# Will this change to a Trainium2 kernel pass its check?

The kernel runs 3 model parts in a row (eva02, sana, gemma270) on the 8 cores of one Trainium2 chip. It is written with Tile and Bass and kept as a source tree under src/, which a build step joins into one file. The check builds it, runs it in the instruction-level simulator with the race detector on, and compares the outputs with a reference. The source before the change passes.

## The change

~~~diff
--- a/src/gemma270/layer.py
+++ b/src/gemma270/layer.py
@@ -26,8 +26,10 @@
     pairs = env.arena.pairs
     with env.lanes.section("g_mlp") as s:
         n = mlp.norm(env, s, t)
-        mlp.down(env, s, t, mlp.gate_up(env, s, t, n))
-        s.uses(*(t[x] for x in "x2_all r_all r_m h_n h2_g ge hid_g part".split()), *pairs[1:3])
+        x = mlp.split(env, s, t)
+        s.hold(s.dve, mlp.down(env, s, t, mlp.gate_up(env, s, t, n)), t["part"])
+        mlp.residual_rows(env, s, t, x)
+        s.uses(*(t[x] for x in "x2_all r_all r_m h_n h2_g ge hid_g x_hi x2_r".split()), *pairs[1:])
         s.reads(env.vec_a.cols, env.consts.half, env.consts.small)
     ex.to_first("parts", lambda rank: t["parts"][:, rank, :], t["part"][:])
     for _ in ex.on_first("parts", t["parts"][:, 1:8, :]):
@@ -36,7 +38,7 @@
     pairs = env.arena.pairs
     with env.lanes.section("g_final") as s:
         mlp.final(env, s, t)
-        s.uses(*(t[x] for x in "parts part y_sum sq r_m h_n x2_all out_T out_g".split()), *pairs[2:])
+        s.uses(*(t[x] for x in "parts part sq r_m r_f y_g x2_r out_g".split()), *pairs[1:3])
         s.reads(env.vec_a.cols, env.consts.half, env.consts.small)
     env.nc.sync.dma_start(out=out[:, :], in_=t["out_g"][0:16, :])
 
--- a/src/gemma270/mlp.py
+++ b/src/gemma270/mlp.py
@@ -1,8 +1,7 @@
 from src.common.linear import accumulate
-from src.common.ops import ADD, FN, MULT
-from src.gemma270.config import DIMS
+from src.common.ops import ADD, FN, MULT, SUB
+from src.gemma270.config import DIMS, EPS
 from src.gemma270.project import bc
-from src.gemma270.rms import rstd
 def norm(env, s, t):
     nc, v = env.nc, env.vec_a
     touch(env, s, t)
@@ -48,29 +47,48 @@
     env.stream.give(s, load, p)
     s.dve.wait(s.pe, p)
     return s.dve.sig(nc.vector.tensor_copy(t["part"][:], ar.bank(5)[:, 0:80]))
+ROWS = ((0, 0, 4), (1, 4, 5))
+def to_rows(env, src, bank, last=True, first=True):
+    for i, a, b in ROWS:
+        for k in range(a, b):
+            out = env.arena.bank(bank + i)[0:16, (k - a) * 128:(k - a) * 128 + 128]
+            v = env.nc.tensor.matmul(out, src[:, k, :], env.consts.ident, start=first and k == a, stop=last and k == b - 1)
+    return v
+def residual_rows(env, s, t, p):
+    nc, ar = env.nc, env.arena
+    s.pe.wait(s.dve, p)
+    to_rows(env, t["x_hi"][:, 0], 6, last=False)
+    p = s.pe.sig(to_rows(env, t["x_hi"][:, 1], 6, first=False))
+    for lane, (i, a, b) in zip((s.act, s.dve), ROWS):
+        lane.wait(s.pe, p)
+        dst, src = t["x2_r"][0:16, a * 128:b * 128], ar.bank(6 + i)[0:16, 0:(b - a) * 128]
+        lane.sig(nc.scalar.copy(dst, src) if lane is s.act else nc.vector.tensor_copy(dst, src))
+def split(env, s, t):
+    nc, xs = env.nc, t["x2_all"][:].rearrange("p r (k b) -> p k r b", k=5)
+    hi, lo = (t["x_hi"][:, i].rearrange("p k (r b) -> p k r b", b=2) for i in range(2))
+    n = s.dve.sig(nc.vector.tensor_copy(hi, xs))
+    s.dve.wait(s.dve, n)
+    return s.dve.sig(nc.vector.tensor_tensor(out=lo, in0=xs, in1=hi, op=SUB))
 def final(env, s, t):
-    nc, ar, v, y = env.nc, env.arena, env.vec_a, t["y_sum"]
-    s.pe.sig(nc.tensor.matmul(ar.bank(6)[:, 0:16], env.consts.ident, env.consts.half[:, 1, 0:16], start=True, stop=True))
+    nc, ar, v = env.nc, env.arena, env.vec_a
+    s.pe.sig(nc.tensor.matmul(ar.bank(4)[:, 0:16], env.consts.ident, env.consts.half[:, 1, 0:16], start=True, stop=True))
     s.act.wait(s.act, s.act.sig(nc.scalar.copy(t["r_m"][0:1, 0:1], env.consts.small[0:1, 0:1])))
-    p = s.pe.sig(accumulate(nc, s, ar.bank(7)[:, 0:80], [(env.consts.ident, t["parts"][:, r, :] if r else t["part"][:]) for r in range(8)]))
+    ps = ar.bank(5)[:, 0:80]
+    p = s.pe.sig(accumulate(nc, s, ps, [(env.consts.ident, t["parts"][:, r, :] if r else t["part"][:]) for r in range(8)]))
     s.act.wait(s.pe, p)
-    n = s.act.sig(nc.scalar.activation(out=t["sq"][:], in_=ar.bank(7)[:, 0:80], func=FN.Square))
+    n = s.act.sig(nc.scalar.activation(out=t["sq"][:], in_=ps, func=FN.Square))
+    s.pe.wait(s.act, n)
     sq = t["sq"][:].rearrange("p (k c) -> p k c", k=5)
-    r = rstd(env, s, [sq[:, k] for k in range(5)], 6, t["r_m"][:], DIMS, (s.act, n))
+    rows = ar.bank(4)[0:16, 32:33]
+    s.act.wait(s.pe, s.pe.sig(accumulate(nc, s, rows, [(sq[:, k], env.consts.ones[:, 0:1]) for k in range(5)])))
+    r = s.act.sig(nc.scalar.activation(out=t["r_f"][0:16, :], in_=rows, func=FN.Abs_reciprocal_sqrt, scale=1.0 / DIMS, bias=env.consts.eps[EPS][0:16, :]))
     g = v.cols[:, v.col["g_g_m2"]:v.col["g_g_m2"] + 5].unsqueeze(2)
-    yg = t["h_n"][:].rearrange("p (k c) -> p k c", k=5)
     s.dve.wait(s.act, n)
-    n = s.dve.sig(nc.vector.tensor_tensor(out=yg, in0=ar.bank(7)[:, 0:80].rearrange("p (k c) -> p k c", k=5), in1=bc(g, [128, 5, 16]), op=MULT))
-    s.dve.wait(s.dve, n)
-    s.dve.wait(*r)
-    n = s.dve.sig(nc.vector.tensor_tensor(out=y[:], in0=yg, in1=bc(t["r_m"][:].unsqueeze(1), [128, 5, 16]), op=MULT))
-    s.dve.wait(s.dve, n)
-    out, xs = t["out_T"][:].rearrange("p k (r b) -> p k r b", b=2), t["x2_all"][:].rearrange("p r (k b) -> p k r b", k=5)
-    s.pe.wait(s.dve, s.dve.sig(nc.vector.tensor_tensor(out=out, in0=y[:].rearrange("p k (r b) -> p k r b", b=2), in1=xs, op=ADD)))
-    for bank, a, b, lane in ((5, 0, 3, s.dve), (6, 3, 5, s.act)):
-        for k in range(a, b):
-            x = nc.tensor.transpose(ar.bank16(bank)[0:16, (k - a) * 128:(k - a) * 128 + 128], t["out_T"][:, k, :], env.consts.ident)
-        lane.wait(s.pe, s.pe.sig(x))
-        dst, src = t["out_g"][0:16, a * 128:b * 128], ar.bank16(bank)[0:16, 0:(b - a) * 128]
-        lane.sig(nc.scalar.copy(dst, src) if lane is s.act else nc.vector.tensor_copy(dst, src))
+    n = s.dve.sig(nc.vector.tensor_tensor(out=t["y_g"][:], in0=ps.rearrange("p (k c) -> p k c", k=5), in1=bc(g, [128, 5, 16]), op=MULT))
+    s.pe.wait(s.dve, n)
+    s.dve.wait(s.pe, s.pe.sig(to_rows(env, t["y_g"][:], 2)))
+    s.dve.wait(s.act, r)
+    for i, a, b in ROWS:
+        cols = slice(a * 128, b * 128)
+        s.dve.sig(nc.vector.scalar_tensor_tensor(out=t["out_g"][0:16, cols], in0=ar.bank(2 + i)[0:16, 0:(b - a) * 128], scalar=t["r_f"][0:16, :], in1=t["x2_r"][0:16, cols], op0=MULT, op1=ADD))
 
--- a/src/gemma270/plan.py
+++ b/src/gemma270/plan.py
@@ -8,8 +8,8 @@
     ("p_T", [128, 2, 18, 4], BF16), ("sums", [128, 8], F32), ("mix_g", [128, 4, 2, 2], BF16), ("r_o", [128, 2], F32),
     ("x2_g", [128, 5, 2], F32), ("sq2", [128, 10], BF16), ("r2_g", [128, 2], F32), ("r_m", [128, 16], F32),
     ("h_n", [128, 80], F32), ("h2_g", [128, 5, 16], BF16), ("ge", [128, 2, 16], F32), ("hid_g", [128, 2, 16], BF16),
-    ("part", [128, 80], BF16), ("y_sum", [128, 5, 16], F32), ("out_T", [128, 5, 16], BF16),
-    ("out_g", [128, 640], BF16),
+    ("part", [128, 80], BF16), ("x_hi", [128, 2, 5, 16], BF16), ("y_g", [128, 5, 16], BF16), ("r_f", [128, 1], F32),
+    ("x2_r", [128, 640], F32), ("out_g", [128, 640], BF16),
 ]
 def plan():
     out = {f"KT{b}": ([128, 2, 2176], BF16, "cache", 17408 + 8704 * b) for b in range(2)} | {"V": ([128, 2, 17, 256], BF16, "cache", 0),
~~~

## Review

The diff removes y_sum and out_T from the tile list of src/gemma270/plan.py and adds x_hi, y_g, r_f and x2_r. This look asks how plan() turns that list into offsets, and which bytes the new tiles take and share.

~~~text
$ cat -n src/gemma270/plan.py | sed -n '1,60p'
1	from src.common.ops import BF16, F32
2	SMALL = [
3	    ("turn_c", [128, 2, 5, 2], F32), ("mask", [128, 8], BF16), ("k_new", [128, 2, 128], BF16), ("hand", [128, 8, 5, 2], BF16), ("sq", [128, 80], BF16), ("r_x", [128, 2], F32), ("e_x", [128, 2], F32), ("r_d", [128, 2], F32), ("r_v", [128, 1], F32),
4	    ("h", [128, 5, 2], BF16), ("tmp", [128, 10], F32), ("sq_qk", [128, 20], BF16), ("r_qk", [128, 10], F32),
5	    ("qk_n", [128, 5, 2, 2], F32), ("qk_u", [128, 5, 2, 2], F32), ("qk_w", [128, 5, 2, 2], F32), ("q_T", [128, 4, 2, 2], BF16),
6	    ("v_new", [128, 256], BF16), ("m_part", [128, 8], BF16),
7	    ("m_one", [128, 1], BF16), ("s_sub", [128, 144], F32),
8	    ("p_T", [128, 2, 18, 4], BF16), ("sums", [128, 8], F32), ("mix_g", [128, 4, 2, 2], BF16), ("r_o", [128, 2], F32),
9	    ("x2_g", [128, 5, 2], F32), ("sq2", [128, 10], BF16), ("r2_g", [128, 2], F32), ("r_m", [128, 16], F32),
10	    ("h_n", [128, 80], F32), ("h2_g", [128, 5, 16], BF16), ("ge", [128, 2, 16], F32), ("hid_g", [128, 2, 16], BF16),
11	    ("part", [128, 80], BF16), ("y_sum", [128, 5, 16], F32), ("out_T", [128, 5, 16], BF16),
12	    ("out_g", [128, 640], BF16),
13	]
14	def plan():
15	    out = {f"KT{b}": ([128, 2, 2176], BF16, "cache", 17408 + 8704 * b) for b in range(2)} | {"V": ([128, 2, 17, 256], BF16, "cache", 0),
16	           "x_in": ([128, 8, 10], BF16, "land", 15904), "x2_all": ([128, 8, 10], F32, "land", 16064), "parts": ([128, 8, 80], BF16, "land", 16384), "r_all": ([128, 8, 2], F32, "land", 19712)}
17	    at = 40192
18	    for name, shape, dt in SMALL:
19	        size = 4 if dt == F32 else 2
20	        for n in shape[1:]:
21	            size *= n
22	        if at + size > 46272:
23	            at = 0
24	        out[name] = (shape, dt, "work", at)
25	        at += -(-size // 32) * 32
26	    return out
~~~

Lines 17 to 25 step by 32-byte-rounded sizes. The head-of-list tiles through part end at work 44384, x_hi, y_g and r_f reach 44896, and 44896 + 2560 exceeds 46272, so x2_r falls to 0 and out_g to 2560. This look asks which lines name the regions work, land and cache and place tiles there.

~~~text
$ grep -rnE '"work"|"land"|"cache"|arena\.tile|46272|plan\(\)' src
src/sana/plan.py:3:    "xh_s": ([128, 1152], BF16, "work", 0),
src/sana/plan.py:4:    "state": ([128, 165], BF16, "work", 2304),
src/sana/plan.py:5:    "rden": ([128, 3, 12], F32, "work", 2912),
src/sana/plan.py:6:    "hT_s": ([128, 9, 128], BF16, "work", 4096),
src/sana/plan.py:7:    "kk": ([128, 2, 576], BF16, "work", 6400),
src/sana/plan.py:8:    "vv": ([128, 2, 18, 33], BF16, "work", 8704),
src/sana/plan.py:9:    "mix_s": ([128, 1152], BF16, "work", 11104),
src/sana/plan.py:10:    "mixT": ([128, 9, 128], BF16, "work", 13408),
src/sana/plan.py:11:    "bd": ([128, 9, 132], BF16, "work", 15712),
src/sana/plan.py:12:    "qT": ([128, 9, 128], BF16, "work", 22144),
src/sana/plan.py:13:    "x3": ([128, 1152], F32, "work", 26752),
src/sana/plan.py:14:    "hidT_s": ([128, 2, 12, 128], BF16, "work", 31360),
src/sana/plan.py:15:    "h2T_s": ([128, 9, 128], BF16, "work", 37888),
src/sana/plan.py:16:    "part_s": ([128, 1152], BF16, "work", 11104),
src/sana/plan.py:17:    "y1": ([128, 1152], BF16, "work", 22144),
src/sana/plan.py:18:    "every": ([128, 8, 165], BF16, "land", 6336),
src/sana/plan.py:19:    "hT_s_par": ([128, 9, 128], BF16, "land", 8992),
src/sana/plan.py:20:    "h2T_s_par": ([128, 9, 128], BF16, "land", 11296),
src/sana/plan.py:21:    "part_s_in": ([128, 1152], BF16, "land", 13600),
src/schedule.py:36:    t = env.arena.place_all(eva02_plan.PLAN | sana_plan.PLAN | gemma_plan.plan())
src/common/arena.py:4:SIZES = {"consts": 6784, "rows": 4480, "cache": 34816, "land": 19808, "work": 46272, "ring": SLOTS * SLOT}
src/gemma270/plan.py:14:def plan():
src/gemma270/plan.py:15:    out = {f"KT{b}": ([128, 2, 2176], BF16, "cache", 17408 + 8704 * b) for b in range(2)} | {"V": ([128, 2, 17, 256], BF16, "cache", 0),
src/gemma270/plan.py:16:           "x_in": ([128, 8, 10], BF16, "land", 15904), "x2_all": ([128, 8, 10], F32, "land", 16064), "parts": ([128, 8, 80], BF16, "land", 16384), "r_all": ([128, 8, 2], F32, "land", 19712)}
src/gemma270/plan.py:22:        if at + size > 46272:
src/gemma270/plan.py:24:        out[name] = (shape, dt, "work", at)
src/eva02/plan.py:3:    "trig": ([128, 2, 1024], BF16, "work", 0),
src/eva02/plan.py:4:    "expand": ([128, 2, 8, 64], BF16, "work", 4096),
src/eva02/plan.py:5:    "angles": ([128, 2, 8, 32], BF16, "work", 8192),
src/eva02/plan.py:6:    "raw": ([128, 3, 1024], BF16, "work", 9216),
src/eva02/plan.py:7:    "x4": ([128, 4, 1024], BF16, "work", 15360),
src/eva02/plan.py:8:    "xh": ([128, 2, 1024], BF16, "work", 9216),
src/eva02/plan.py:9:    "w_gain": ([128, 3, 8, 128], BF16, "work", 23552),
src/eva02/plan.py:10:    "turn": ([128, 2, 2, 512], BF16, "work", 15360),
src/eva02/plan.py:11:    "probs": ([128, 6, 2, 512], BF16, "work", 23552),
src/eva02/plan.py:12:    "recip": ([128, 512], F32, "work", 35840),
src/eva02/plan.py:13:    "x_own": ([128, 1024], BF16, "work", 39936),
src/eva02/plan.py:14:    "xh_m": ([128, 1024], BF16, "work", 37888),
src/eva02/plan.py:15:    "bias": ([128, 3], F32, "work", 44032),
src/eva02/plan.py:16:    "bias16": ([128, 8], BF16, "work", 44064),
(63 lines in all)
~~~

The region work holds sana xh_s at 0, state at 2304, rden at 2912 and eva02 trig at 0 to 4096, all under the new x2_r (0 to 2560) and out_g (2560 to 3840). Line 36 of src/schedule.py places all three models' tiles. What order does that file give to the layers that use them?

~~~text
$ cat -n src/schedule.py | sed -n '1,80p'
1	from concourse import mybir
2	from src.common import exchange
3	from src.common.outputs import Gathered
4	from src.common.rowbias import spread
5	from src.eva02 import layer as eva02_layer
6	from src.eva02 import loads as eva02_loads
7	from src.eva02 import plan as eva02_plan
8	from src.gemma270 import cache
9	from src.gemma270 import layer as gemma_layer
10	from src.gemma270 import loads as gemma_loads
11	from src.gemma270 import plan as gemma_plan
12	from src.sana import layer as sana_layer
13	from src.sana import loads as sana_loads
14	from src.sana import plan as sana_plan
15	def add_loads(env):
16	    e, s, g = (lambda n: env.ins["eva02_" + n]), (lambda n: env.ins["sana_" + n]), (lambda n: env.ins["gemma270_" + n])
17	    eva, sana, st, gemma = eva02_loads.loads(e), sana_loads.loads(s), env.stream, gemma_loads.weights(g)
18	    keys = [gemma_loads.keys(g, i) for i in range(4)]
19	    for loads, fence in (
20	        (eva[:1], "start"),
21	        (keys[0] + eva[1:10] + keys[1], "mix"),
22	        (eva[10:12], "h_mlp"),
23	        (eva[12:] + sana[:3], "stats"),
24	        (sana[3:4], "part"),
25	        (sana[4:6] + keys[2], "h_s"),
26	        (sana[6:9], "states"),
27	        (sana[9:14] + keys[3] + sana[14:15], "h2_s"),
28	        (sana[15:] + gemma[:3], "part_s"),
29	        (gemma[3:5], "tokens"),
30	    ):
31	        st.add(loads)
32	        st.fence(fence)
33	    st.add(gemma[5:])
34	def run(env, outs):
35	    add_loads(env)
36	    t = env.arena.place_all(eva02_plan.PLAN | sana_plan.PLAN | gemma_plan.plan())
37	    e, n = (lambda x: env.ins["eva02_" + x]), (lambda x: env.ins["sana_" + x])
38	    env.stream.then("start", lambda s: spread(env, s, "b_gu", t["b_gu"], [(t["b_gu"][:, i], e(x)) for i, x in enumerate(("b_gate", "b_up"))]))
39	    env.stream.then("mix", lambda s: (
40	        spread(env, s, "b_kv", t["b_kv"], [(t["b_kv"][:, i], n(x)) for i, x in enumerate(("b_k", "b_v"))]),
41	        spread(env, s, "b_md", t["b_md"], [(t["b_md"][:], n("b_mdown"))])))
42	    env.stream.then("h_mlp", lambda s: cache.load_values(env, s, t, 0))
43	    env.stream.then("stats", lambda s: cache.load_values(env, s, t, 1))
44	    y0, y1 = (Gathered(env, f"y{i}", t[n], w, outs[i]) for i, (n, w) in enumerate((("y", 1024), ("y1", 1152))))
45	    with exchange.opened(env.tc, t, [y0.rows, y1.rows]) as cc, env.tc.manual_schedule(engines={mybir.EngineType.Pool}):
46	        ex = exchange.Exchange(env.tc, cc)
47	        sana_layer.enter_section(env, t, ex, eva02_layer.run(env, t, ex))
48	        up = sana_layer.attention_section(env, t, ex)
49	        y0.send(ex)
50	        ex.to_partner(("h2_s", t["h2T_s_par"][:], t["h2T_s"][:]))
51	        y0.store(ex, 0, 512)
52	        down, keys = sana_layer.up_section(env, t, ex, up)
53	        ex.to_partner(("part_s", t["part_s_in"][:], t["part_s"][:]))
54	        y0.store(ex, 512, 1024)
55	        sana_layer.down_section(env, t, ex, down)
56	        y1.send(ex)
57	        gemma_layer.attention_section(env, t, keys)
58	        ex.gathers(("x2", t["x2_all"][:], t["x2_g"][:].rearrange("p k b -> p (k b)")), ("r2", t["r_all"][:], t["r2_g"][:]))
59	        y1.store(ex, 0, 512)
60	        gemma_layer.mlp_section(env, t, ex)
61	        y1.store(ex, 512, 1024)
62	        gemma_layer.final_section(env, t, outs[2])
~~~

The grep showed work tiles of sana and eva02 below 3840 bytes and place_all at line 36 of src/schedule.py; SIZES stands at src/common/arena.py line 4. How does arena.py place tiles, and does it record which tiles overlap or leave that to the sections?

~~~text
$ cat -n src/common/arena.py | sed -n '1,60p'
1	from concourse import mybir
2	F32, BF16 = mybir.dt.float32, mybir.dt.bfloat16
3	SLOT, SLOTS = 7168, 14
4	SIZES = {"consts": 6784, "rows": 4480, "cache": 34816, "land": 19808, "work": 46272, "ring": SLOTS * SLOT}
5	REGIONS, TOTAL = {}, 0
6	for _name, _size in SIZES.items():
7	    REGIONS[_name] = (TOTAL, _size)
8	    TOTAL += _size
9	class Arena:
10	    def __init__(self, nc, ctx):
11	        self.nc, self.base = nc, -(-nc.sbuf_base // 64) * 64
12	        ctx.enter_context(nc.sbuf_tensor("arena", [128, TOTAL + 64], mybir.dt.uint8))
13	        self.pairs = [ctx.enter_context(nc.psum_tensor(f"pair{i}", [128, 1024], F32)) for i in range(4)]
14	    def place(self, name, shape, dtype, region, at):
15	        size = mybir.dt.size(dtype)
16	        for n in shape[1:]:
17	            size *= n
18	        start, length = REGIONS[region]
19	        assert at % 32 == 0 and at + size <= length, (name, region, at, size, length)
20	        return self.nc.alloc_sbuf_tensor_at(name, shape, dtype, offset=self.base + start + at)
21	    def place_all(self, plan):
22	        return {n: self.place(n, *p) for n, p in plan.items()}
23	    def bank(self, i):
24	        return self.pairs[i // 2][:, i % 2 * 512:i % 2 * 512 + 512]
25	    def bank16(self, i):
26	        return self.bank(i).bitcast(BF16)
~~~

The diff calls s.hold, s.uses, s.dve.sig and env.lanes.section, and the overlap found in work makes their meaning decisive. What do section, hold, uses, wait and sig do about order between one section and the next?

~~~text
$ cat -n src/common/lanes.py | sed -n '1,80p'
1	from contextlib import contextmanager
2	class Lane:
3	    def __init__(self, eng, sem):
4	        self.eng, self.sem, self.n, self.seen = eng, sem, 0, {}
5	    def sig(self, inst):
6	        inst.then_inc(self.sem, 1)
7	        self.n += 1
8	        return self.n
9	    def wait(self, other, n):
10	        if n > self.seen.get(id(other), 0):
11	            self.seen[id(other)] = n
12	            self.eng.wait_ge(other.sem, n)
13	    def wait_dma(self, sem, n):
14	        self.eng.wait_ge(sem, n)
15	class Section:
16	    def __init__(self, nc, sems):
17	        self.pe, self.act, self.dve, self.pool = (
18	            Lane(e, s) for e, s in zip((nc.tensor, nc.scalar, nc.vector, nc.gpsimd), sems)
19	        )
20	        self.done, self.all, self.read, self.late, self.norm_read = {}, [], [], [], {}
21	    def hold(self, lane, n, *tensors):
22	        self.done.setdefault((lane.sem, n), []).extend(t[:] for t in tensors)
23	    def hold_all(self, waits, *tensors):
24	        for w in waits:
25	            self.hold(*w, *tensors)
26	    def uses(self, *tensors):
27	        self.all.extend(tensors)
28	    def reads(self, *tensors):
29	        self.read.extend(tensors)
30	    def close(self):
31	        first = max(self.pe.n - 1, 1)
32	        for tensor, given in self.late:
33	            if not given():
34	                self.hold(self.pe, first, tensor)
35	        self.hold(self.dve, 1, *self.read)
36	        lanes = [x for x in (self.pe, self.act, self.dve, self.pool) if x.n]
37	        for x in lanes:
38	            self.hold(x, x.n, *self.all)
39	        return self.done
40	class Lanes:
41	    def __init__(self, tc):
42	        self.tc = tc
43	        self.sets = [[tc.alloc_semaphore(f"{e}{i}") for e in ("pe", "act", "dve", "pool")] for i in range(2)]
44	        self.turn = 0
45	    @contextmanager
46	    def section(self, name):
47	        s = Section(self.tc.nc, self.sets[self.turn])
48	        self.turn ^= 1
49	        done = {}
50	        with self.tc.tile_critical(name=name, done=done):
51	            yield s
52	            done.update(s.close())
~~~

Schedule.py puts sana's down section ahead of gemma's g_mlp, arena.py checks 32-byte alignment and region bounds and places by offset, and lanes.py makes hold bind tensors to a semaphore count. The order at x2_r's bytes stays open. Which lanes, banks and counts do norm, gate_up and down in mlp.py use before residual_rows takes banks 6 and 7?

~~~text
$ cat -n src/gemma270/mlp.py | sed -n '1,55p'
1	from src.common.linear import accumulate
2	from src.common.ops import ADD, FN, MULT
3	from src.gemma270.config import DIMS
4	from src.gemma270.project import bc
5	from src.gemma270.rms import rstd
6	def norm(env, s, t):
7	    nc, v = env.nc, env.vec_a
8	    touch(env, s, t)
9	    g = v.cols[:, v.col["g_g_m"]:v.col["g_g_m"] + 5]
10	    out, xs = t["h2_g"][:].rearrange("p k (r b) -> p k r b", b=2), t["x2_all"][:].rearrange("p r (k b) -> p k r b", k=5)
11	    return s.dve.sig(nc.vector.tensor_tensor(out=out, in0=xs, in1=bc(g.unsqueeze(2).unsqueeze(3), [128, 5, 8, 2]), op=MULT))
12	def touch(env, s, t):
13	    nc = env.nc
14	    s.pe.sig(nc.tensor.matmul(env.arena.bank(2)[:, 0:16], env.consts.ident, env.consts.half[:, 1, 0:16], start=True, stop=True))
15	    a = s.act.sig(nc.scalar.copy(t["r_m"][0:1, 0:1], env.consts.small[0:1, 0:1]))
16	    s.act.wait(s.act, a)
17	def gate_up(env, s, t, ready):
18	    nc, ar = env.nc, env.arena
19	    load, w = env.stream.take(s)
20	    s.pe.wait(s.dve, ready)
21	    done = []
22	    for i in range(2):
23	        for m in range(2):
24	            pairs = [(w[:, i, k, m * 128:m * 128 + 128], t["h2_g"][:, k, :]) for k in range(5)]
25	            v = accumulate(nc, s, ar.bank(3 + i)[:, m * 16:m * 16 + 16], pairs)
26	        done.append(s.pe.sig(v))
27	    env.stream.give(s, load, done[1])
28	    r = bc(t["r_all"][:].rearrange("p r b -> p (r b)").unsqueeze(1), [128, 2, 16])
29	    scaled = []
30	    for i in range(2):
31	        s.dve.wait(s.pe, done[i])
32	        out = t["h_n"][:, i * 32:i * 32 + 32].rearrange("p (m c) -> p m c", m=2)
33	        scaled.append((out, s.dve.sig(nc.vector.tensor_tensor(out=out, in0=ar.bank(3 + i)[:, 0:32].rearrange("p (m c) -> p m c", m=2), in1=r, op=MULT))))
34	    (gate, n), (up, u) = scaled
35	    s.act.wait(s.dve, n)
36	    a = s.act.sig(nc.scalar.activation(out=t["ge"][:], in_=gate, func=FN.Gelu_apprx_tanh))
37	    nc.scalar.preload_act_table_set("abs_reciprocal_sqrt_and_small")
38	    s.dve.wait(s.dve, u)
39	    s.dve.wait(s.act, a)
40	    return s.dve.sig(nc.vector.tensor_tensor(out=t["hid_g"][:], in0=up, in1=t["ge"][:], op=MULT))
41	def down(env, s, t, ready):
42	    nc, ar = env.nc, env.arena
43	    load, w = env.stream.take(s)
44	    s.pe.wait(s.dve, ready)
45	    for m in range(5):
46	        v = accumulate(nc, s, ar.bank(5)[:, m * 16:m * 16 + 16], [(w[:, k, m * 128:m * 128 + 128], t["hid_g"][:, k, :]) for k in range(2)])
47	    p = s.pe.sig(v)
48	    env.stream.give(s, load, p)
49	    s.dve.wait(s.pe, p)
50	    return s.dve.sig(nc.vector.tensor_copy(t["part"][:], ar.bank(5)[:, 0:80]))
51	def final(env, s, t):
52	    nc, ar, v, y = env.nc, env.arena, env.vec_a, t["y_sum"]
53	    s.pe.sig(nc.tensor.matmul(ar.bank(6)[:, 0:16], env.consts.ident, env.consts.half[:, 1, 0:16], start=True, stop=True))
54	    s.act.wait(s.act, s.act.sig(nc.scalar.copy(t["r_m"][0:1, 0:1], env.consts.small[0:1, 0:1])))
55	    p = s.pe.sig(accumulate(nc, s, ar.bank(7)[:, 0:80], [(env.consts.ident, t["parts"][:, r, :] if r else t["part"][:]) for r in range(8)]))
~~~

In mlp.py gate_up uses banks 3 and 4, down bank 5 and touch bank 2, so banks 6 and 7 are free inside g_mlp; norm's signal is DVE count 1 and split's are 2 and 3. In to_rows k after the first in a bank has start False. What do the docs say of start and of tile_critical's done?

~~~text
$ grep -rnE 'start=|start flag|`start`|has_written|pending.zero|zero region|accumulation group|tile_critical|manual_schedule|alloc_sbuf_tensor_at' docs
(library or docs, not printed)
~~~

The answer on start: docs/trainium-docs/memories/02-psum.md (lines 13, 14, 105) says it clears written bits of the whole bank for the quadrants written, so later columns in to_rows overwrite and the low pass adds. 02-tile.md has rules on tile_critical and aliases from line 118 on. How are entry waits and aliases under done handled?

~~~text
$ cat -n docs/trainium-docs/programming-models/02-tile.md | sed -n '114,178p'
(library or docs, not printed)
~~~

Lines 153 and 154 of 02-tile.md answer: under done=, Tile holds an instruction of the body back for earlier work on what it accesses. Tensors that alloc_sbuf_tensor_at put on shared bytes under different names count as aliases (handles built by hand do not), and at a body's edges accesses to them are ordered as overlapping accesses to one tensor are. Listing governs how later code waits for the body; item 1 needs true values. The grep printed eva02 plan lines 3 to 16, all in work, and was cut. Which other eva02 tiles share bytes 0 to 3840 or 44384 to 44896?

~~~text
$ cat -n src/eva02/plan.py | sed -n '1,50p'
1	from src.common.ops import BF16, F32
2	PLAN = {
3	    "trig": ([128, 2, 1024], BF16, "work", 0),
4	    "expand": ([128, 2, 8, 64], BF16, "work", 4096),
5	    "angles": ([128, 2, 8, 32], BF16, "work", 8192),
6	    "raw": ([128, 3, 1024], BF16, "work", 9216),
7	    "x4": ([128, 4, 1024], BF16, "work", 15360),
8	    "xh": ([128, 2, 1024], BF16, "work", 9216),
9	    "w_gain": ([128, 3, 8, 128], BF16, "work", 23552),
10	    "turn": ([128, 2, 2, 512], BF16, "work", 15360),
11	    "probs": ([128, 6, 2, 512], BF16, "work", 23552),
12	    "recip": ([128, 512], F32, "work", 35840),
13	    "x_own": ([128, 1024], BF16, "work", 39936),
14	    "xh_m": ([128, 1024], BF16, "work", 37888),
15	    "bias": ([128, 3], F32, "work", 44032),
16	    "bias16": ([128, 8], BF16, "work", 44064),
17	    "x2": ([128, 1024], F32, "work", 0),
18	    "h2T": ([128, 8, 128], BF16, "land", 17664),
19	    "gate_b": ([128, 448], F32, "work", 4096),
20	    "silu": ([128, 3, 448], BF16, "work", 6144),
21	    "b_kv": ([128, 2, 576], BF16, "work", 30720),
22	    "b_md": ([128, 1152], BF16, "work", 33024),
23	    "up_b": ([128, 448], F32, "work", 27520),
24	    "hid": ([128, 2, 1344], BF16, "work", 8832),
25	    "hidT": ([128, 2, 11, 128], BF16, "work", 14208),
26	    "y": ([128, 1152], BF16, "work", 19840),
27	    "part_out": ([128, 1024], BF16, "work", 37888),
28	    "stat": ([128, 2, 24], F32, "consts", 5952),
29	    "stat_all": ([128, 2, 2, 24], F32, "consts", 6144),
30	    "own": ([128, 8, 128], BF16, "land", 0),
31	    "h2T_par": ([128, 8, 128], BF16, "land", 2048),
32	    "part_in": ([128, 1024], BF16, "land", 4096),
33	    "stat_par": ([128, 2, 24], F32, "land", 6144),
34	    "val": ([128, 8, 128], BF16, "cache", 18432),
35	    "qk": ([128, 2, 1024], BF16, "cache", 20480),
36	    "m_row": ([128, 1024], BF16, "cache", 24576),
37	    "mix": ([128, 8, 128], BF16, "cache", 26624),
38	    "max_part": ([128, 8, 2, 2], F32, "cache", 28672),
39	    "max_neg": ([128, 2, 8], BF16, "cache", 28800),
40	    "b_gu": ([128, 2, 1344], BF16, "cache", 28928),
41	}
42	PLAN |= {f"{h}{i}": ([128, 8, 128], BF16, "cache", 8192 * n + 2048 * i) for n, h in enumerate("ab") for i in range(4)}
~~~

Line 17 adds eva02 x2 at 0 to 4096; y ends at 19840 + 2304 = 22144. Bytes 44384 to 44896 have no eva02 neighbour. The aliases of x2_r and out_g read so far are trig, eva02 x2, xh_s, state and rden. Which lines use them, and does a uses or hold list in an earlier section carry each?

~~~text
$ grep -rnE 'xh_s|rden|\bstate\b|\btrig\b|"x2"|x2 ' src
src/sana/layer.py:20:    s.uses(*(t[n] for n in ("xh_s", "hT_s", "every", "qT", "bd", "mix_s", "mixT", "rden", "y")))
src/sana/layer.py:30:    ex.gather("states", t["every"][:], t["state"][:])
src/sana/mlp.py:29:    nc, ar, xh, v = env.nc, env.arena, t["xh_s"], env.vec_b
src/sana/mlp.py:40:    s.hold(s.act, s.act.sig(env.nc.scalar.copy(t["rden"][0:1, 0, 0:1], env.consts.small[0:1, 0:1])), pairs[1])
src/sana/plan.py:3:    "xh_s": ([128, 1152], BF16, "work", 0),
src/sana/plan.py:4:    "state": ([128, 165], BF16, "work", 2304),
src/sana/plan.py:5:    "rden": ([128, 3, 12], F32, "work", 2912),
src/sana/enter.py:11:    nc, ar, x, xh, v = env.nc, env.arena, t["y"], t["xh_s"], env.vec_b
src/sana/enter.py:63:def state(env, s, t, got):
src/sana/enter.py:75:    n = s.dve.sig(nc.vector.tensor_copy(t["state"][64:128, 0:132], ar.bank(6)[64:128, 0:132]))
src/sana/enter.py:76:    a = s.act.sig(nc.scalar.copy(t["state"][0:64, :], ar.bank(6)[0:64, 0:165]))
src/sana/enter.py:77:    s.hold_all([(s.dve, n), (s.act, a)], t["state"], ar.pairs[3])
src/sana/enter.py:81:    x2 = add_partner(env, s, t)
src/sana/enter.py:103:    s.uses(*(t[n] for n in ("xh_s", "kk", "vv", "bd", "part_in", "x2", "hidT", "b_kv")))
src/sana/enter.py:107:    s.hold(s.pool, s.pool.sig(env.nc.gpsimd.memset(t["state"][64:128, 132:165], 0.0)), t["state"])
src/sana/enter.py:112:    state(env, s, t, got)
src/sana/attend.py:69:        rd = t["rden"][:, b].rearrange("p (j h) -> p j h", h=4)
src/schedule.py:58:        ex.gathers(("x2", t["x2_all"][:], t["x2_g"][:].rearrange("p k b -> p (k b)")), ("r2", t["r_all"][:], t["r2_g"][:]))
src/common/exchange.py:4:NAMES = ("h0", "h1", "h2", "h3", "mix", "h_mlp", "stats", "part", "h_s", "states", "h2_s", "part_s", "tokens", "x2", "r2", "parts", "y0", "y1", "sent")
src/eva02/tables.py:27:            dst, ps = t["trig"][:, i, half(ch)], ar.bank16(BANKS[ch][i])[:, 0:512]
src/eva02/project.py:46:        self.scaled[u] = b, s.dve.sig(nc.vector.tensor_tensor(out=t["turn"][:, b], in0=raw, in1=t["trig"][:, :, half(ch)], op=MULT))
src/eva02/gate.py:12:    s.act.sig(nc.scalar.copy(t["x2"][:, 896:1024], ar.bank(2)[:, 0:128]))
src/eva02/gate.py:13:    a = s.act.sig(nc.scalar.copy(t["x2"][:, 0:896], ar.pairs[0][:, 0:896]))
src/eva02/gate.py:14:    s.hold(s.act, a, t["x2"], ar.pairs[0], ar.pairs[1])
src/eva02/plan.py:3:    "trig": ([128, 2, 1024], BF16, "work", 0),
src/eva02/plan.py:17:    "x2": ([128, 1024], F32, "work", 0),
src/eva02/attention.py:94:    names = ("a0", "a1", "a2", "a3", "b0", "b1", "b2", "b3", "w_gain", "bias", "bias16", "raw", "trig", "turn", "qk", "val", "probs", "m_row", "max_part", "max_neg")
src/eva02/hidden.py:90:    return s.dve.sig(env.nc.vector.tensor_tensor(out=t["x2"][:], in0=t["x2"][:], in1=t["part_in"][:], op=ADD))
src/eva02/hidden.py:95:    return s.dve.sig(env.nc.vector.tensor_tensor(out=t["y"][:, cols], in0=t["x2"][:, cols], in1=env.arena.bank(bank)[:, 0:cols.stop - cols.start], op=ADD))
~~~

The grep shows uses or holds for xh_s, state, rden and x2 in some sections and trig in a tuple of names at src/eva02/attention.py line 94, but src/sana/mlp.py lines 29 and 40 touch xh_s and rden, and rden's one uses list is layer.py line 20. Does that line's section contain the mlp.py calls, or does another section leave them unlisted?

~~~text
$ grep -rnE '^def |section\(|uses\(|mlp\.|attend\.|"rden"|"xh_s"' src/sana
src/sana/config.py:9:def first(m):
src/sana/config.py:11:def rows(m):
src/sana/config.py:13:def cols(n):
src/sana/layer.py:6:def attention(env, s, t):
src/sana/layer.py:7:    q = attend.query(env, s, t)
src/sana/layer.py:9:    bd = attend.gather_states(env, s, t, keys)
src/sana/layer.py:10:    norm = mlp.out_projection(env, s, t, attend.mix(env, s, t, q, bd))
src/sana/layer.py:11:    turner, loads = mlp.second_norm(env, s, t, norm), []
src/sana/layer.py:16:    p = mlp.up(env, s, t["h2T_s"], loads, (0, 1, 2), range(FIRST_STEPS), before=turn)
src/sana/layer.py:18:    mlp.keep_residual(env, s, t, p)
src/sana/layer.py:20:    s.uses(*(t[n] for n in ("xh_s", "hT_s", "every", "qT", "bd", "mix_s", "mixT", "rden", "y")))
src/sana/layer.py:23:def enter_section(env, t, ex, loads):
src/sana/layer.py:24:    with env.lanes.section("s_enter") as s:
src/sana/layer.py:28:    with env.lanes.section("s_keys") as s:
src/sana/layer.py:32:def attention_section(env, t, ex):
src/sana/layer.py:33:    with env.lanes.section("s_attention") as s:
src/sana/layer.py:37:def up_section(env, t, ex, up):
src/sana/layer.py:39:    with env.lanes.section("s_up") as s:
src/sana/layer.py:44:        own = mlp.gelu(env, s, t, 0, (0, 1, 2), mlp.up(env, s, t["h2T_s"], up, (0, 1, 2), range(FIRST_STEPS, 9), after=between))
src/sana/layer.py:46:        par = mlp.gelu(env, s, t, 1, (3, 4, 5), mlp.up(env, s, t["h2T_s_par"], up, (3, 4, 5), range(9), give=True))
src/sana/layer.py:47:        done = mlp.down(env, s, t, 1, down, (6, 7, 0), par, [own[3]])
src/sana/layer.py:57:        s.uses(t["h2T_s"], t["h2T_s_par"])
src/sana/layer.py:61:def down_section(env, t, ex, down):
src/sana/layer.py:63:    with env.lanes.section("s_down") as s:
src/sana/layer.py:76:        done = mlp.down(env, s, t, 0, down, (2, 3, 4), None, [], order=((0, 1), (2,)), after=after, marks=left)
src/sana/layer.py:81:        s.uses(t["x3"], t["part_s_in"], t["hidT_s"], *env.arena.pairs[1:4])
src/sana/mlp.py:8:def out_projection(env, s, t, turner):
src/sana/mlp.py:28:def second_norm(env, s, t, norm):
src/sana/mlp.py:29:    nc, ar, xh, v = env.nc, env.arena, t["xh_s"], env.vec_b
src/sana/mlp.py:33:def keep_residual(env, s, t, p):
src/sana/mlp.py:40:    s.hold(s.act, s.act.sig(env.nc.scalar.copy(t["rden"][0:1, 0, 0:1], env.consts.small[0:1, 0:1])), pairs[1])
src/sana/mlp.py:42:def up(env, s, src, loads, banks, ks, give=False, before=None, after=None):
src/sana/mlp.py:59:def gelu(env, s, t, tile, banks, n):
src/sana/mlp.py:68:def down(env, s, t, tile, loads, banks, hid, free, order=((0, 1, 2),), after=None, marks=None):
src/sana/plan.py:3:    "xh_s": ([128, 1152], BF16, "work", 0),
src/sana/plan.py:5:    "rden": ([128, 3, 12], F32, "work", 2912),
src/sana/enter.py:10:def first_norm(env, s, t, last, x2):
src/sana/enter.py:11:    nc, ar, x, xh, v = env.nc, env.arena, t["y"], t["xh_s"], env.vec_b
src/sana/enter.py:29:def key_value(env, s, t, tile, h, banks, before=()):
src/sana/enter.py:51:def evacuate(env, s, t, tile, banks, i, n, p):
(52 lines in all)
~~~

Layer.py lines 10, 11 and 18 call mlp functions inside attention, whose uses at line 20 list xh_s and rden, and line 33 opens s_attention for it, likely calling attention. The section's lanes thus close these aliases. The diff also needs SUB, EPS, consts.ones, consts.eps and consts.ident: where are they set, and with which values and types?

~~~text
$ grep -rnE 'self\.(ones|eps|ident)\b|consts\.(ones|eps)\b|\bones\b.*=|\beps\b.*=|EPS.*=|SUB\b.*=|ident\b *=|def on_first|def to_first|Abs_reciprocal_sqrt' src
src/sana/config.py:1:EPS = 1e-5
src/sana/config.py:2:DEN_EPS = 1e-6
src/sana/layer.py:5:FIRST_STEPS = 4
src/sana/layer.py:16:    p = mlp.up(env, s, t["h2T_s"], loads, (0, 1, 2), range(FIRST_STEPS), before=turn)
src/sana/layer.py:44:        own = mlp.gelu(env, s, t, 0, (0, 1, 2), mlp.up(env, s, t["h2T_s"], up, (0, 1, 2), range(FIRST_STEPS, 9), after=between))
src/sana/attend.py:72:            n = s.dve.sig(nc.vector.tensor_scalar(out=rd, in0=heads[:, :, :, 32], scalar1=env.consts.eps[DEN_EPS], scalar2=None, op0=ADD))
src/sana/attend.py:77:            n = s.act.sig(nc.scalar.activation(out=rd, in_=heads[:, :, :, 32], func=FN.Abs_reciprocal_sqrt, bias=env.consts.eps[DEN_EPS], scale=1.0))
src/common/rowbias.py:21:    def open(self, ones, out, key, cols, stop=False):
src/common/rowbias.py:23:        return self.nc.tensor.matmul(out, ones[p:p + 1, :], self.tile[p:p + 1, at + cols.start:at + cols.stop], start=True, stop=stop)
src/common/turn.py:4:        self.nc, self.s, self.arena, self.ident, self.tiles, self.banks = nc, s, arena, ident, tiles, banks
src/common/turn.py:14:            v = nc.tensor.transpose(self.arena.bank16(bank)[0:p, j * 128:j * 128 + 128], src, self.ident)
src/common/norm.py:8:        self.nc, self.s, self.m, self.eps, self.n = env.tc.nc, s, env.norms[site], env.consts.eps[eps], 0
src/common/norm.py:24:        self.ready = s.act.sig(nc.scalar.activation(out=m["rs"][:], in_=m["mv"][:, 1:2], func=FN.Abs_reciprocal_sqrt, bias=self.eps, scale=1.0))
src/common/norm.py:29:        return s.dve, s.dve.sig(self.nc.vector.tensor_scalar(out=out, in0=src, scalar1=m["mv"][:, 0:1], scalar2=m["rs"][:, 0:1], op0=SUB, op1=MULT))
src/common/consts.py:16:        self.ident, self.rot, self.ones = (self.half[:, i, :] for i in range(3))
src/common/consts.py:18:        self.eps = {1e-6: self.small[:, 0:1], 1e-5: self.small[:, 1:2]}
src/common/consts.py:24:        for v, ap in self.eps.items():
src/common/ops.py:3:ADD, SUB, MULT, MAX, MIN = (getattr(mybir.AluOpType, n) for n in ("add", "subtract", "mult", "max", "min"))
src/common/exchange.py:38:    def to_first(self, name, slot, in_):
src/common/exchange.py:42:    def on_first(self, name, out, announce=True):
src/gemma270/config.py:1:EPS = 1e-6
src/gemma270/project.py:33:    return s.dve.sig(env.nc.vector.tensor_scalar(out=t["e_x"][:], in0=ps, scalar1=EPS / DIMS, scalar2=EPS * EPS, op0=MULT, op1=ADD))
src/gemma270/project.py:59:    s.act.wait(s.pe, s.pe.sig(accumulate(nc, s, sums, [(env.consts.ones, sq[:, :, j]) for j in range(2)])))
src/gemma270/project.py:63:        r = s.act.sig(nc.scalar.activation(out=rq[:, :, b], in_=sums[:, :, b], func=FN.Abs_reciprocal_sqrt, scale=1.0 / HEAD, bias=t["e_x"][:, b:b + 1]))
src/gemma270/rms.py:9:    s.act.wait(s.pe, s.pe.sig(accumulate(nc, s, ps, [(env.consts.ones, sq) for sq in squares])))
src/gemma270/rms.py:10:    return s.act, s.act.sig(nc.scalar.activation(out=out, in_=ps, func=FN.Abs_reciprocal_sqrt, scale=1.0 / width, bias=env.consts.eps[EPS]))
src/gemma270/attend.py:45:    s.dve.wait(s.pe, s.pe.sig(nc.tensor.matmul(ar.bank(5)[:, 0:144], env.consts.ones, t["p_T"][:].rearrange("p b t g -> p (b t g)"), start=True, stop=True)))
src/eva02/mixing.py:50:            self.nc.tensor.matmul(self.ar.pairs[out_pair][ROWS[h], 512:1024], self.c.ones[:, 0:64], self.t["turn"][:, n // 2 % 2, h, :], start=False, stop=False)
src/eva02/config.py:1:EPS = 1e-6
src/eva02/hidden.py:16:        ready.append(s.act.sig(nc.scalar.activation(out=m[i]["rs"][:], in_=m[i]["mv"][:, 1:2], func=FN.Abs_reciprocal_sqrt, bias=env.consts.eps[EPS], scale=1.0)))
src/eva02/hidden.py:24:        n = s.dve.sig(nc.vector.tensor_scalar(out=hid[:, a:b], in0=hid[:, a:b], scalar1=m["mv"][:, 0:1], scalar2=m["rs"][:], op0=SUB, op1=MULT))
src/eva02/hidden.py:36:    return env.rows.open(env.consts.ones, env.arena.bank(bank)[:, 0:cols.stop - cols.start], "e_b_down", cols)
~~~

The grep answers it: consts.ones, ident and eps are slices in src/common/consts.py lines 16 and 18, EPS is 1e-6, SUB stands in src/common/ops.py line 3, and rms.py lines 9 and 10 use the same ones, scale and eps. Values and types of half were not printed. The remaining question is whether the check confirms that the moved tiles and new bank order hold.

## Verdict

1. The change carries the residual as x_hi plus a remainder through PE in g_mlp, and moves normalisation after the transpose in g_final. In src/gemma270/plan.py, the offset after r_f is 44896; 44896 + 2560 exceeds 46272, so x2_r falls to 0 and out_g to 2560, ending at 3840.
2. This weighs most. Those bytes hold trig, eva02 x2, xh_s, state and rden. By 02-tile.md lines 153 and 154, as put above, accesses to these aliases are ordered at a body's edges: arena.py line 20 places them with alloc_sbuf_tensor_at under different names. Lists: src/eva02/attention.py 94 (likely), gate.py 14, src/sana/enter.py 77, 103 and 107, layer.py 20. Schedule.py lines 47 to 62 run these layers earlier. y1 (22144) and y (19840), possibly still being sent, lie clear.
3. Banks: g_mlp uses 2 to 5 in mlp.py, and 6 and 7 for the residual; pairs[1:] lists them. g_final uses 2 to 5; pairs[1:3] lists them.
4. start=True clears the written bits of the whole bank for the quadrants that the matmul writes, so later columns overwrite and the low pass accumulates.
5. part is released at the DVE count of its copy, its last use in g_mlp; the count is true.
6. PE waits for split, for sq and for y_g; ACT and DVE wait for PE; DVE waits for r_f. No cycle appears.
7. ones, eps and scale match rms.py. The halves keep precision.
8. Open: exchange.py and the rest of gemma's layer.py were not read; a fault there is unlikely.

Forecast: passes.

## The check

~~~text
tile_stack_eva02_sana_gemma270.py: 48 modules, 2156 lines
Relative error of output 0 in the simulator: 4.933e-03
Relative error of output 1 in the simulator: 4.370e-03
Relative error of output 2 in the simulator: 5.977e-03
1 passed
~~~

## What the pass rests on

The check passed; output 2 has relative error 5.977e-03, so the moved tiles and bank order hold. A candidate is the DVE wait on r ahead of the last operations of final, the diff's one visible order from ACT's write of r_f to DVE's read. Do the printed lines leave another path from ACT to DVE there?

~~~text
$ cat -n src/gemma270/mlp.py | sed -n '50,98p'
50	ROWS = ((0, 0, 4), (1, 4, 5))
51	def to_rows(env, src, bank, last=True, first=True):
52	    for i, a, b in ROWS:
53	        for k in range(a, b):
54	            out = env.arena.bank(bank + i)[0:16, (k - a) * 128:(k - a) * 128 + 128]
55	            v = env.nc.tensor.matmul(out, src[:, k, :], env.consts.ident, start=first and k == a, stop=last and k == b - 1)
56	    return v
57	def residual_rows(env, s, t, p):
58	    nc, ar = env.nc, env.arena
59	    s.pe.wait(s.dve, p)
60	    to_rows(env, t["x_hi"][:, 0], 6, last=False)
61	    p = s.pe.sig(to_rows(env, t["x_hi"][:, 1], 6, first=False))
62	    for lane, (i, a, b) in zip((s.act, s.dve), ROWS):
63	        lane.wait(s.pe, p)
64	        dst, src = t["x2_r"][0:16, a * 128:b * 128], ar.bank(6 + i)[0:16, 0:(b - a) * 128]
65	        lane.sig(nc.scalar.copy(dst, src) if lane is s.act else nc.vector.tensor_copy(dst, src))
66	def split(env, s, t):
67	    nc, xs = env.nc, t["x2_all"][:].rearrange("p r (k b) -> p k r b", k=5)
68	    hi, lo = (t["x_hi"][:, i].rearrange("p k (r b) -> p k r b", b=2) for i in range(2))
69	    n = s.dve.sig(nc.vector.tensor_copy(hi, xs))
70	    s.dve.wait(s.dve, n)
71	    return s.dve.sig(nc.vector.tensor_tensor(out=lo, in0=xs, in1=hi, op=SUB))
72	def final(env, s, t):
73	    nc, ar, v = env.nc, env.arena, env.vec_a
74	    s.pe.sig(nc.tensor.matmul(ar.bank(4)[:, 0:16], env.consts.ident, env.consts.half[:, 1, 0:16], start=True, stop=True))
75	    s.act.wait(s.act, s.act.sig(nc.scalar.copy(t["r_m"][0:1, 0:1], env.consts.small[0:1, 0:1])))
76	    ps = ar.bank(5)[:, 0:80]
77	    p = s.pe.sig(accumulate(nc, s, ps, [(env.consts.ident, t["parts"][:, r, :] if r else t["part"][:]) for r in range(8)]))
78	    s.act.wait(s.pe, p)
79	    n = s.act.sig(nc.scalar.activation(out=t["sq"][:], in_=ps, func=FN.Square))
80	    s.pe.wait(s.act, n)
81	    sq = t["sq"][:].rearrange("p (k c) -> p k c", k=5)
82	    rows = ar.bank(4)[0:16, 32:33]
83	    s.act.wait(s.pe, s.pe.sig(accumulate(nc, s, rows, [(sq[:, k], env.consts.ones[:, 0:1]) for k in range(5)])))
84	    r = s.act.sig(nc.scalar.activation(out=t["r_f"][0:16, :], in_=rows, func=FN.Abs_reciprocal_sqrt, scale=1.0 / DIMS, bias=env.consts.eps[EPS][0:16, :]))
85	    g = v.cols[:, v.col["g_g_m2"]:v.col["g_g_m2"] + 5].unsqueeze(2)
86	    s.dve.wait(s.act, n)
87	    n = s.dve.sig(nc.vector.tensor_tensor(out=t["y_g"][:], in0=ps.rearrange("p (k c) -> p k c", k=5), in1=bc(g, [128, 5, 16]), op=MULT))
88	    s.pe.wait(s.dve, n)
89	    s.dve.wait(s.pe, s.pe.sig(to_rows(env, t["y_g"][:], 2)))
90	    s.dve.wait(s.act, r)
91	    for i, a, b in ROWS:
92	        cols = slice(a * 128, b * 128)
93	        s.dve.sig(nc.vector.scalar_tensor_tensor(out=t["out_g"][0:16, cols], in0=ar.bank(2 + i)[0:16, 0:(b - a) * 128], scalar=t["r_f"][0:16, :], in1=t["x2_r"][0:16, cols], op0=MULT, op1=ADD))
~~~

The lines 72 to 93 answer it: DVE waits at 86 for Square, before ACT's r_f write, and at 89 for PE, whose waits at 80 and 88 are on Square and on y_g. No printed path from line 84 to line 93 remains but line 90. With that wait gone, does the check find the missing order, and in what words?

Line 90 of src/gemma270/mlp.py makes DVE wait until ACT has written r_f at line 84; line 93 reads r_f as its scalar. DVE's other waits, at 86 and 89, reach ACT only as far as Square, because PE waits for Square and y_g and never for r in these lines. Between the instructions of one tile_critical body Tile puts no waits of its own (02-tile.md, line 118). Without line 90 the write of r_f and the read by DVE are unordered on each core, since line 62 of src/schedule.py calls final_section without a branch on the core, so the race detector should report a data race on r_f.

~~~diff
--- a/src/gemma270/mlp.py
+++ b/src/gemma270/mlp.py
@@ -87,7 +87,6 @@
     n = s.dve.sig(nc.vector.tensor_tensor(out=t["y_g"][:], in0=ps.rearrange("p (k c) -> p k c", k=5), in1=bc(g, [128, 5, 16]), op=MULT))
     s.pe.wait(s.dve, n)
     s.dve.wait(s.pe, s.pe.sig(to_rows(env, t["y_g"][:], 2)))
-    s.dve.wait(s.act, r)
     for i, a, b in ROWS:
         cols = slice(a * 128, b * 128)
         s.dve.sig(nc.vector.scalar_tensor_tensor(out=t["out_g"][0:16, cols], in0=ar.bank(2 + i)[0:16, 0:(b - a) * 128], scalar=t["r_f"][0:16, :], in1=t["x2_r"][0:16, cols], op0=MULT, op1=ADD))
~~~

Data race: the build passes, and the race detector likely stops the run with RaceCondition on r_f between ACT's activation at line 84 and DVE's scalar_tensor_tensor at line 93.

~~~text
tile_stack_eva02_sana_gemma270.py: 48 modules, 2155 lines
E   concourse.bass_interp.WorkerRaceCondition: Worker process crashed during simulation: 2 (exit code 1), 3 (exit code 1), 4 (exit code 1), 5 (exit code 1), 6 (exit code 1), 7 (exit code 1), 8 (exit code 1)
E   Worker 2 raised bass_rust.RaceCondition: Single-core race (core 1)
E   READ(timed_kernel/r_f_248) without proper synchronization with prior op WRITE(timed_kernel/r_f_248) which is Activation instruction #165, but this READ is only synchronized with Activation instructions through #164.
E   Prior Instruction I-14575 : ACT Activation wait:S[pe0]>=94 out=[dt.float32@timed_kernel/r_f_248_set:[[1, 16], [1, 1]]] in=[dt.float32@pair2_set+32:[[1024, 16], [1, 1]], dt.float32@timed_kernel/small_110_set:[[8, 16], [1, 1]], 0.0015625, 0] func=ActivationFunctionType.Abs_reciprocal_sqrt  update:S[act0]++1 layer=timed_kernel
E   Current Instruction I-14585 : DVE TensorScalarPtr wait:S[pe0]>=95 out=[dt.bfloat16@timed_kernel/out_g_250_set:[[640, 16], [1, 512]]] in=[dt.float32@pair1_set:[[1024, 16], [1, 512]], dt.float32@timed_kernel/r_f_248_set:[[1, 16], [1, 1]], dt.float32@timed_kernel/x2_r_249_set:[[640, 16], [1, 512]]] op0=AluOpType.mult reverse0=False op1=AluOpType.add reverse1=False apply_transpose=False is_tensor_scalar_addr=False is_scalar_tensor_tensor=True is_tensor_tensor_scan=False negate_second_output=False  update:S[dve0]++1 layer=timed_kernel
E   Prior WRITE AP: PhysicalAccessPattern(ap=[[1, 16], [1, 1]], offset=0, dtype=dt.float32, dynamic_ap_info=None, memref='timed_kernel/r_f_248', memsetref='timed_kernel/r_f_248_set', shape_register=None, bass_ap=None)
E   Current READ AP: PhysicalAccessPattern(ap=[[1, 16], [1, 1]], offset=0, dtype=dt.float32, dynamic_ap_info=None, memref='timed_kernel/r_f_248', memsetref='timed_kernel/r_f_248_set', shape_register=None, bass_ap=None)
E   Shadow view of prior WRITE:2293
E   Shadow view of current READ:2293
E   Prior Instruction Traceback:
E     File "test_sim_stack_eva02_sana_gemma270.py", line 1161, in test_tile_stack_eva02_sana_gemma270
E       _rtest()
E     File "test_sim_stack_eva02_sana_gemma270.py", line 867, in test_tile_stack_eva02_sana_gemma270
E       _ret = tile_stack_eva02_sana_gemma270_kernel(tc, ins, outs)
E     File "src/main.py:17, in tile_stack_eva02_sana_gemma270_kernel
E       schedule__run(common_env__Env(tc, common_arena__Arena(tc.nc, ctx), ins), outs)
E     File "src/schedule.py:62, in schedule__run
E       gemma270_layer__final_section(env, t, outs[2])
E     File "src/gemma270/layer.py:40, in gemma270_layer__final_section
E       gemma270_mlp__final(env, s, t)
E     File "src/gemma270/mlp.py:84, in gemma270_mlp__final
E       r = s.act.sig(nc.scalar.activation(out=t["r_f"][0:16, :], in_=rows, func=common_ops__FN.Abs_reciprocal_sqrt, scale=1.0 / gemma270_config__DIMS, bias=env.consts.eps[gemma270_config__EPS][0:16, :]))
E   Current Instruction Traceback:
E     File "test_sim_stack_eva02_sana_gemma270.py", line 1161, in test_tile_stack_eva02_sana_gemma270
E       _rtest()
E     File "test_sim_stack_eva02_sana_gemma270.py", line 867, in test_tile_stack_eva02_sana_gemma270
E       _ret = tile_stack_eva02_sana_gemma270_kernel(tc, ins, outs)
E     File "src/main.py:17, in tile_stack_eva02_sana_gemma270_kernel
E       schedule__run(common_env__Env(tc, common_arena__Arena(tc.nc, ctx), ins), outs)
E     File "src/schedule.py:62, in schedule__run
E       gemma270_layer__final_section(env, t, outs[2])
E     File "src/gemma270/layer.py:40, in gemma270_layer__final_section
E       gemma270_mlp__final(env, s, t)
E     File "src/gemma270/mlp.py:92, in gemma270_mlp__final
E       s.dve.sig(nc.vector.scalar_tensor_tensor(out=t["out_g"][0:16, cols], in0=ar.bank(2 + i)[0:16, 0:(b - a) * 128], scalar=t["r_f"][0:16, :], in1=t["x2_r"][0:16, cols], op0=common_ops__MULT, op1=common_ops__ADD))
E   caused by RuntimeError: in instruction I-14585: OpDebugInfo(OpDebugInfoData { op_name: None, tensorizer_id: None, filename: Some("tile_stack_eva02_sana_gemma270.py"), lineno: Some(1542), bass_funcname: Some("gemma270_mlp__final"), kernel_name: Some("test_tile_stack_eva02_sana_gemma270:timed_kernel"), 
E   (The other workers' errors are in this exception's `raised`, and on stderr.)
1 failed
~~~

## Why

In final of src/gemma270/mlp.py as changed, ACT writes r_f at line 84 and DVE reads it as the scalar of its last operations. DVE's wait on r at line 90 orders the two: its waits at 86 and 89 reach ACT only as far as Square. With line 90 removed, core 1 raised RaceCondition on r_f: the read was synchronized with Activation instructions through #164, while the write was #165. With line 90 the check passed. The runs do not isolate the placement of x2_r at work 0 and out_g at 2560, the banks, or the start flags in to_rows. To carry away: in final, before the change and in the version that passed, DVE waited for ACT's signal before using the reciprocal root, and the run without that wait raced.

Read before the verdict: src/gemma270/plan.py:1-60, src/schedule.py:1-80, src/common/arena.py:1-60, src/common/lanes.py:1-80, src/gemma270/mlp.py:1-55, docs/trainium-docs/programming-models/02-tile.md:114-178, src/eva02/plan.py:1-50.
